# Will this change to a Trainium2 kernel pass its check?

The kernel runs 4 model parts in a row (aimv2, gmlpb, mamba370, rnnt) on the 8 cores of one Trainium2 chip. It is written with Tile and Bass and kept as a source tree under src/, which a build step joins into one file. The check builds it, runs it in the instruction-level simulator with the race detector on, and compares the outputs with a reference. The source before the change passes.

## The change

~~~diff
--- a/src/aimv2/attention.py
+++ b/src/aimv2/attention.py
@@ -22,37 +22,50 @@
     def exp(self):
         self.p, self.pt = self.env.tile("att_p"), self.env.tile("att_pt")
         self.env.nc.scalar.activation(out=self.p[:], in_=self.s[:, :T], func=ACT.Exp, bias=self.bias, accum_out=self.total)
-    def turn(self, h):
-        nc, self.ps = self.env.nc, self.env.bank(self.t_banks[h], [128, 8, 128], BF16)
-        for j in range(HALF):
-            nc.tensor.transpose(out=self.ps[:, j, :], in_=self.p[:, 128 * (HALF * h + j) : 128 * (HALF * h + j + 1)], identity=self.env.consts.ident[:])
-        (nc.vector.tensor_copy if h else nc.scalar.copy)(out=self.pt[:, HALF * h : HALF * h + HALF, :], in_=self.ps[:, :HALF, :])
+    def turn(self):
+        nc, self.ps = self.env.nc, [self.env.bank(b, [128, 8, 128], BF16) for b in self.t_banks]
+        for h, ps in enumerate(self.ps):
+            for j in range(HALF):
+                nc.tensor.transpose(out=ps[:, j, :], in_=self.p[:, 128 * (HALF * h + j) : 128 * (HALF * h + j + 1)], identity=self.env.consts.ident[:])
+            nc.vector.tensor_copy(out=self.pt[:, HALF * h : HALF * h + HALF, :], in_=ps[:, :HALF, :])
     def values(self):
-        nc, self.o = self.env.nc, self.env.tile("att_o")
-        o = self.ps[:, HALF : HALF + 2, :].rearrange("p a b -> p (a b)").bitcast(F32)
+        nc = self.env.nc
+        self.acc = self.ps[1][:, HALF : HALF + 2, :].rearrange("p a b -> p (a b)").bitcast(F32)
         for j in range(TILES):
-            nc.tensor.matmul(o, self.pt[:, j, :], self.qkv.v[:, j, :], start=j == 0, stop=j == TILES - 1)
-        nc.vector.reciprocal(out=self.inv, in_=self.total)
-        nc.vector.tensor_scalar(out=self.o[:], in0=o, scalar1=self.inv, scalar2=None, op0=ALU.mult)
+            nc.tensor.matmul(self.acc, self.pt[:, j, :], self.qkv.v[:, j, :], start=j == 0, stop=j == TILES - 1)
+    def inverse(self):
+        self.env.nc.vector.reciprocal(out=self.inv, in_=self.total)
+    def divide(self):
+        self.o = self.env.tile("att_o")
+        self.env.nc.scalar.activation(out=self.o[:], in_=self.acc, func=ACT.Copy, scale=self.inv)
+    def turn_back(self, bank):
+        self.back = bank[:, HALF + 2, :]
+        self.env.nc.tensor.transpose(out=self.back, in_=self.o[:], identity=self.env.consts.ident[:])
     def emit(self):
-        ps = self.ps[:, HALF + 2, :]
-        self.env.nc.tensor.transpose(out=ps, in_=self.o[:], identity=self.env.consts.ident[:])
-        self.env.nc.scalar.copy(out=self.out, in_=ps.rearrange("p (c n) -> p c n", c=self.out.shape[1]))
+        self.env.nc.scalar.copy(out=self.out, in_=self.back.rearrange("p (c n) -> p c n", c=self.out.shape[1]))
 def pipelined(env, qkv, mix, tiles):
     blocks = [Block(env, qkv, mix, i, 3 * (n % 2), (6, 7)) for n, i in enumerate(tiles)]
-    blocks[0].scores()
-    blocks[0].top_of_row()
+    for b in blocks[:2]:
+        b.scores()
+        b.top_of_row()
+    blocks[0].exp()
+    qkv.finish()
     for n, b in enumerate(blocks):
-        b.exp()
         if n + 1 < len(blocks):
-            blocks[n + 1].scores()
-            blocks[n + 1].top_of_row()
+            blocks[n + 1].exp()
+        b.turn()
+        if n:
+            blocks[n - 1].turn_back(b.ps[0])
+        if n + 2 < len(blocks):
+            blocks[n + 2].scores()
+            blocks[n + 2].top_of_row()
+        b.values()
+        b.inverse()
         if n:
             blocks[n - 1].emit()
-        b.turn(0)
-        b.turn(1)
-        b.values()
-    blocks[-1].emit()
+        b.divide()
+    b.turn_back(b.ps[1])
+    b.emit()
 def in_background(env, qkv, mix, tiles):
     for i in tiles:
         b = Block(env, qkv, mix, i, 4, (7, 7))
@@ -61,11 +74,13 @@
         yield
         b.exp()
         yield
-        b.turn(0)
-        b.turn(1)
+        b.turn()
         yield
         b.values()
+        b.inverse()
+        b.divide()
         yield
+        b.turn_back(b.ps[1])
         b.emit()
         yield
 
--- a/src/aimv2/norm_in.py
+++ b/src/aimv2/norm_in.py
@@ -31,9 +31,9 @@
     def turn(self):
         self.ps = []
         for xn in self.xn:
-            ps = self.banks.tile([128, DK, 128], BF16)
+            ps, dims = self.banks.tile([128, DK, 128], BF16), xn[:].rearrange("t (p k) -> t k p", k=DK)
             for k in range(DK):
-                self.env.nc.tensor.transpose(out=ps[:, k, :], in_=xn[:, 128 * k : 128 * k + 128], identity=self.env.consts.ident[:])
+                self.env.nc.tensor.transpose(out=ps[:, k, :], in_=dims[:, k, :], identity=self.env.consts.ident[:])
             self.ps.append(ps)
     def store(self, pair):
         for j, ps in enumerate(self.ps):
@@ -45,17 +45,20 @@
         warm(env, 14)
         for n in range(pairs):
             self.squares(n)
+            qkv.store()
             if n:
                 self.store(n - 1)
             self.scale(n)
             self.turn()
-            if n == 0:
+            if n == 1:
                 qkv.fold()
             if n < 2:
                 warm(env, 5)
             qkv.after_pair(n - 1)
         self.store(pairs - 1)
+        qkv.store()
         qkv.after_pair(pairs - 1)
+        qkv.store()
 def own_x(env, part):
     xo, x, pid = env.tile(f"x_own_{part}"), env.ins["aimv2_x"], env.pid
     for at, n, base in {"ab": ((0, A, 0), (A, B, B0)), "c": ((0, C, C0),)}[part]:
--- a/src/aimv2/plan.py
+++ b/src/aimv2/plan.py
@@ -6,6 +6,8 @@
         "x": Buf([128, 1024], BF16, "start", "a_norm", 10),
         "xn": Buf([128, 1024], BF16, "a_norm", "a_norm", 4),
         "x_sq": Buf([128, 1024], BF16, "a_norm", "a_norm", 2),
+        "g_a16": Buf([128, DK], BF16, "start", "a_norm"),
+        "g_a": Buf([128, DK], F32, "start", "a_norm"),
         "x_rs": Buf([128, 2], F32, "start", "a_norm", 4),
         "hT": Buf([128, DK, T], BF16, "a_norm", "a_oproj"),
         "w_qkv": Buf([128, 3, DK, E], BF16, "start", "a_oproj"),
@@ -47,5 +49,5 @@
         }
         for half in range(2):
             b[f"y0_{part}{half}"] = Buf([n, 512], BF16, "g_in" if part == "ab" else "r_in", "end")
-    return b | vectors.bufs("aimv2", 16, "start", "a_norm", "m_in")
+    return b | vectors.bufs("aimv2", 8, "start", "a_att", "m_in")
 
--- a/src/aimv2/qkv.py
+++ b/src/aimv2/qkv.py
@@ -1,21 +1,29 @@
 from src.aimv2.config import DK, E, SCALE
 from src.common.env import ACT, ALU
 class Qkv:
-    def __init__(self, env, vec):
-        self.env, self.vec = env, vec
+    def __init__(self, env):
+        self.env, self.waiting = env, []
         self.hT, self.w = env.tile("hT"), env.tile("w_qkv")
         self.qT, self.kT, self.v = (env.tile(n) for n in ("qT", "kT", "v"))
         self.banks = env.banks([2, 3, 4, 5])
     def load(self, key):
-        self.env.stream.load(self.w[:, "qkv".index(key)], self.env.ins[f"aimv2_w_{key}"].rearrange("(k p) e -> p k e", p=128))
+        self.env.stream.load(self.w[:, "qkv".index(key)], self.env.ins[f"aimv2_w_{key}"].rearrange("(p k) e -> p k e", k=DK))
+    def load_gain(self):
+        self.gain16, self.gain = self.env.tile("g_a16"), self.env.tile("g_a")
+        self.env.stream.load(self.gain16[:], self.env.ins["aimv2_g_a"].rearrange("(p k) -> p k", k=DK))
     def fold(self):
+        self.env.nc.vector.tensor_copy(out=self.gain[:], in_=self.gain16[:])
         for k in range(DK):
-            self.env.nc.vector.tensor_scalar(out=self.w[:, :, k, :], in0=self.w[:, :, k, :], scalar1=self.vec.col("g_a", k), scalar2=None, op0=ALU.mult)
+            self.env.nc.vector.tensor_scalar(out=self.w[:, :, k, :], in0=self.w[:, :, k, :], scalar1=self.gain[:, k : k + 1], scalar2=None, op0=ALU.mult)
     def project(self, j, t0, n):
         nc, ps, dst = self.env.nc, self.banks.tile([128, 512]), (self.qT, self.kT)[j]
         for k in range(DK):
             nc.tensor.matmul(ps[:, :n], self.w[:, j, k, :], self.hT[:, k, t0 : t0 + n], start=k == 0, stop=k == DK - 1)
-        nc.scalar.activation(out=dst[:, t0 : t0 + n], in_=ps[:, :n], func=ACT.Copy, scale=1.0 if j else SCALE)
+        self.waiting.append((dst[:, t0 : t0 + n], ps[:, :n], 1.0 if j else SCALE))
+    def store(self):
+        for out, ps, scale in self.waiting:
+            self.env.nc.scalar.activation(out=out, in_=ps, func=ACT.Copy, scale=scale)
+        self.waiting = []
     def value(self, tiles):
         nc, ps = self.env.nc, self.banks.tile([128, 4, E])
         for c, i in enumerate(tiles):
@@ -26,15 +34,17 @@
         if pair == 1:
             self.project(1, 0, 512)
         if pair == 2:
-            self.value(range(4))
             self.project(0, 0, 512)
         if pair == 3:
             self.project(1, 512, 512)
         if pair == 4:
             self.project(1, 1024, 256)
-            self.project(0, 512, 256)
-            self.value(range(4, 8))
-            self.value(range(8, 10))
+    def finish(self):
+        for tiles in (range(4), range(4, 8), range(8, 10)):
+            self.value(tiles)
+        self.project(0, 512, 256)
+        self.store()
     def query_c(self):
         self.project(0, 768, 512)
+        self.store()
 
--- a/src/aimv2/stages.py
+++ b/src/aimv2/stages.py
@@ -11,16 +11,17 @@
 class Aimv2:
     def __init__(self, env):
         self.env, ins = env, env.ins
-        self.vec = Vectors(env, "aimv2", [("g_a", ins["aimv2_g_a"], 128), ("g_m", ins["aimv2_g_m"], 128)])
-        self.qkv, self.mlp = Qkv(env, self.vec), Mlp(env)
+        self.vec = Vectors(env, "aimv2", [("g_m", ins["aimv2_g_m"], 128)])
+        self.qkv, self.mlp = Qkv(env), Mlp(env)
     def attend(self):
         env, qkv = self.env, self.qkv
         norm = NormIn(env, qkv)
         norm.load([0, 1])
-        self.vec.load()
-        for key, tiles in (("k", (2, 3)), ("v", (4, 5)), ("q", (6, 7, 8, 9))):
+        qkv.load_gain()
+        for key, tiles in (("k", (2, 3)), ("q", (4, 5)), ("v", (6, 7, 8, 9))):
             qkv.load(key)
             norm.load(tiles)
+        self.vec.load()
         env.load_pid()
         own = {"ab": own_x(env, "ab")}
         self.mlp.load_up(0, 1)
@@ -28,9 +29,9 @@
         env.stream.load(self.w_o[:], env.ins["aimv2_w_o"].rearrange("(k p) d -> p k d", p=128))
         own["c"] = own_x(env, "c")
         self.mlp.load_up(1, 3)
-        self.vec.turn(7)
         norm.run()
         pipelined(env, qkv, self.mix, PARTS["ab"][1])
+        self.vec.turn(7)
         self.xT = {"ab": own_xT(env, "ab", own["ab"], 6), "c": own_xT(env, "c", own["c"], 7)}
     def cross(self):
         env, got = self.env, self.env.tile("got_ab")
~~~

## Review

The diff rewrites the block pipeline in src/aimv2/attention.py and moves stores in Qkv. In attention.py from its first line: which PSUM banks do scores and the transposed tiles use, and where do bias, total and inv live?

~~~text
$ cat -n src/aimv2/attention.py | sed -n '1,75p'
1	from src.aimv2.config import CHUNKS, E, T, TILES
2	from src.common.arena import BF16, F32
3	from src.common.env import ACT, ALU, AX
4	from src.common.tokens import A, B0, C0
5	HALF = TILES // 2
6	def owner_view(mix, tile):
7	    t0 = 128 * tile
8	    n, col, t0 = (64, 0, t0) if t0 < B0 else (32, A, t0 - B0) if t0 < C0 else (64, 0, t0 - C0)
9	    return mix[:, t0 // n : (t0 + 128) // n, col : col + n]
10	class Block:
11	    def __init__(self, env, qkv, mix, i, s_bank, t_banks):
12	        self.env, self.qkv, self.i, self.out = env, qkv, i, owner_view(mix, i)
13	        self.s_bank, self.t_banks = s_bank, t_banks
14	    def scores(self):
15	        env, nc, qkv = self.env, self.env.nc, self.qkv
16	        self.s, st = env.bank(self.s_bank, [128, 1536]), env.tile("att_s")
17	        self.bias, self.total, self.inv = (st[:, j : j + 1] for j in range(3))
18	        for t0, n in CHUNKS:
19	            nc.tensor.matmul(self.s[:, t0 : t0 + n], qkv.qT[:, 128 * self.i : 128 * self.i + 128], qkv.kT[:, t0 : t0 + n], start=True, stop=True)
20	    def top_of_row(self):
21	        self.env.nc.vector.tensor_reduce(out=self.bias, in_=self.s[:, :T], axis=AX.X, op=ALU.max, negate=True)
22	    def exp(self):
23	        self.p, self.pt = self.env.tile("att_p"), self.env.tile("att_pt")
24	        self.env.nc.scalar.activation(out=self.p[:], in_=self.s[:, :T], func=ACT.Exp, bias=self.bias, accum_out=self.total)
25	    def turn(self, h):
26	        nc, self.ps = self.env.nc, self.env.bank(self.t_banks[h], [128, 8, 128], BF16)
27	        for j in range(HALF):
28	            nc.tensor.transpose(out=self.ps[:, j, :], in_=self.p[:, 128 * (HALF * h + j) : 128 * (HALF * h + j + 1)], identity=self.env.consts.ident[:])
29	        (nc.vector.tensor_copy if h else nc.scalar.copy)(out=self.pt[:, HALF * h : HALF * h + HALF, :], in_=self.ps[:, :HALF, :])
30	    def values(self):
31	        nc, self.o = self.env.nc, self.env.tile("att_o")
32	        o = self.ps[:, HALF : HALF + 2, :].rearrange("p a b -> p (a b)").bitcast(F32)
33	        for j in range(TILES):
34	            nc.tensor.matmul(o, self.pt[:, j, :], self.qkv.v[:, j, :], start=j == 0, stop=j == TILES - 1)
35	        nc.vector.reciprocal(out=self.inv, in_=self.total)
36	        nc.vector.tensor_scalar(out=self.o[:], in0=o, scalar1=self.inv, scalar2=None, op0=ALU.mult)
37	    def emit(self):
38	        ps = self.ps[:, HALF + 2, :]
39	        self.env.nc.tensor.transpose(out=ps, in_=self.o[:], identity=self.env.consts.ident[:])
40	        self.env.nc.scalar.copy(out=self.out, in_=ps.rearrange("p (c n) -> p c n", c=self.out.shape[1]))
41	def pipelined(env, qkv, mix, tiles):
42	    blocks = [Block(env, qkv, mix, i, 3 * (n % 2), (6, 7)) for n, i in enumerate(tiles)]
43	    blocks[0].scores()
44	    blocks[0].top_of_row()
45	    for n, b in enumerate(blocks):
46	        b.exp()
47	        if n + 1 < len(blocks):
48	            blocks[n + 1].scores()
49	            blocks[n + 1].top_of_row()
50	        if n:
51	            blocks[n - 1].emit()
52	        b.turn(0)
53	        b.turn(1)
54	        b.values()
55	    blocks[-1].emit()
56	def in_background(env, qkv, mix, tiles):
57	    for i in tiles:
58	        b = Block(env, qkv, mix, i, 4, (7, 7))
59	        b.scores()
60	        b.top_of_row()
61	        yield
62	        b.exp()
63	        yield
64	        b.turn(0)
65	        b.turn(1)
66	        yield
67	        b.values()
68	        yield
69	        b.emit()
70	        yield
~~~

Scores take env.bank with 1536 columns, at bank 0 or 3 in pipelined() and at bank 4 in in_background, which passes (7, 7) as t_banks. The storage of bias, total and inv is the tile att_s. How does src/common/env.py define env.bank, env.banks and env.tile?

~~~text
$ cat -n src/common/env.py | sed -n '1,70p'
1	from contextlib import ExitStack
2	from concourse import mybir
3	from src.common.arena import Arena, Banks
4	ALU, ACT, AX = mybir.AluOpType, mybir.ActivationFunctionType, mybir.AxisListType
5	class Env:
6	    def __init__(self, tc, ins, outs, stages, bufs):
7	        self.tc, self.nc, self.ins, self.outs = tc, tc.nc, ins, outs
8	        self.stack, self.plan = ExitStack(), (stages, bufs)
9	    def __enter__(self):
10	        self.arena = Arena(self, *self.plan)
11	        self.tile, self.bank = self.arena.tile, self.arena.bank
12	        return self
13	    def load_pid(self):
14	        self.pid = self.nc.sync.partition_id()
15	    def __exit__(self, *exc):
16	        return self.stack.__exit__(*exc)
17	    def pool(self, name):
18	        return self.stack.enter_context(self.tc.sbuf_pool(name=name, bufs=1))
19	    def psum_pool(self, name):
20	        return self.stack.enter_context(self.tc.psum_pool(name=name, bufs=1))
21	    def banks(self, banks):
22	        return Banks(self.arena, banks)
~~~

env.bank and env.tile are methods of Arena and env.banks gives a Banks object, so the lines of env.py did not show what happens to a displaced tile. From line 3 of env.py, how does src/common/arena.py place a bank and rotate the bufs of an SBUF tile?

~~~text
$ cat -n src/common/arena.py | sed -n '1,80p'
1	from dataclasses import dataclass
2	from math import prod
3	from concourse import mybir
4	BF16, F32 = mybir.dt.bfloat16, mybir.dt.float32
5	LIMIT, BANK = 206 * 1024, 2048
6	@dataclass
7	class Buf:
8	    shape: list
9	    dtype: object
10	    born: str
11	    dies: str
12	    slots: int = 1
13	    @property
14	    def bytes(self):
15	        size = prod(self.shape[1:]) * (2 if self.dtype == BF16 else 4)
16	        return (size + 31) // 32 * 32 * self.slots
17	def place(bufs, stages):
18	    at, done = {}, []
19	    for name, b in sorted(bufs.items(), key=lambda kv: (-kv[1].bytes, kv[0])):
20	        lo, hi = stages.index(b.born), stages.index(b.dies)
21	        assert lo <= hi, name
22	        off = 0
23	        for o, size, l, h in sorted(done):
24	            if l <= hi and lo <= h and o < off + b.bytes and off < o + size:
25	                off = o + size
26	        at[name] = off
27	        done.append((off, b.bytes, lo, hi))
28	    top = max(o + s for o, s, _, _ in done)
29	    assert top <= LIMIT, f"SBUF plan needs {top} of {LIMIT} bytes"
30	    return at
31	class Arena:
32	    def __init__(self, env, stages, bufs):
33	        self.bufs, self.at, self.count = bufs, place(bufs, stages), {}
34	        self.sbuf, self.psum = env.pool("arena"), env.psum_pool("banks")
35	    def tile(self, name, shape=None):
36	        b, n = self.bufs[name], self.count.get(name, 0)
37	        self.count[name] = n + 1
38	        off = self.at[name] + b.bytes // b.slots * (n % b.slots)
39	        return self.sbuf.tile(list(shape or b.shape), b.dtype, offset=off, name=f"{name}_{n}")
40	    def bank(self, i, shape, dtype=F32):
41	        n = self.count[i] = self.count.get(i, 0) + 1
42	        return self.psum.tile(list(shape), dtype, offset=BANK * i, name=f"bank{i}_{n}")
43	class Banks:
44	    def __init__(self, arena, banks):
45	        self.arena, self.banks, self.n = arena, list(banks), 0
46	    def tile(self, shape, dtype=F32):
47	        self.n += 1
48	        return self.arena.bank(self.banks[(self.n - 1) % len(self.banks)], shape, dtype)
~~~

The arena.py lines 40 to 48 showed fixed PSUM offsets and round robin; a three-bank scores tile at bank 3 overlaps banks 3, 4 and 5, which Qkv also uses, and finish() is issued before exp of block 1. Open hazards: that overlap, (7, 7) double tile, att_s and att_o slots, SBUF placement. Where do the docs handle overlap and release of tiles with an offset?

~~~text
$ grep -rnE 'overlap|def release|deadlock|offset: int|offset=' docs
(library or docs, not printed)
~~~

How many slots does src/aimv2/plan.py give att_s, att_p, att_pt and att_o?

~~~text
$ cat -n src/aimv2/plan.py | sed -n '1,54p'
1	from src.aimv2.config import DK, E, HEADS, HT, LOADS, PARTS, T, TILES
2	from src.common import vectors
3	from src.common.arena import BF16, F32, Buf
4	def bufs():
5	    b = {
6	        "x": Buf([128, 1024], BF16, "start", "a_norm", 10),
7	        "xn": Buf([128, 1024], BF16, "a_norm", "a_norm", 4),
8	        "x_sq": Buf([128, 1024], BF16, "a_norm", "a_norm", 2),
9	        "x_rs": Buf([128, 2], F32, "start", "a_norm", 4),
10	        "hT": Buf([128, DK, T], BF16, "a_norm", "a_oproj"),
11	        "w_qkv": Buf([128, 3, DK, E], BF16, "start", "a_oproj"),
12	        "qT": Buf([128, T], BF16, "a_qkv", "m_in"),
13	        "kT": Buf([128, T], BF16, "a_qkv", "m_in"),
14	        "v": Buf([128, TILES, E], BF16, "a_qkv", "m_in"),
15	        "att_p": Buf([128, T], BF16, "a_att", "m_in", 2),
16	        "att_pt": Buf([128, TILES, 128], BF16, "a_att", "m_in", 2),
17	        "att_s": Buf([128, 4], F32, "a_att", "m_in", 4),
18	        "att_o": Buf([128, E], BF16, "a_att", "m_in", 2),
19	        "w_o": Buf([128, HEADS, 1024], BF16, "a_norm", "m_in"),
20	        "w_dn0": Buf([128, HT, 512], BF16, "a_qkv", "a_mlp"),
21	        "w_dn1": Buf([128, HT, 512], BF16, "m_out", "end"),
22	        "hid_ab": Buf([128, HT, 96], BF16, "a_mlp", "end"),
23	        "act_ab": Buf([128, 2, 96], F32, "a_mlp", "a_mlp", 3),
24	        "w_guC": Buf([128, 2, DK, 352], BF16, "m_mix", "r_mlp"),
25	        "w_dnC": Buf([128, 3, 1024], BF16, "m_mix", "end"),
26	        "h2_c_all": Buf([128, DK, 512], BF16, "m_mix", "r_mlp"),
27	        "act_c": Buf([128, 512], F32, "r_rec", "end", 2),
28	        "hid_c": Buf([128, 3, 512], BF16, "r_in", "end"),
29	        "part_c": Buf([128, 8, DK, 64], BF16, "r_mlp", "end"),
30	        "sums_c": Buf([128, 8, DK, 64], BF16, "r_mlp", "end"),
31	    }
32	    for i, (_, n) in enumerate(LOADS):
33	        b[f"w_gu{i}"] = Buf([128, 2, DK, 128 * n], BF16, "a_norm", "a_mlp")
34	    for part, att, o, up, end in (("ab", "a_att", "a_oproj", "a_mlp", "end"), ("c", "a_oproj", "m_in", "m_mix", "end")):
35	        n = PARTS[part][0]
36	        b |= {
37	            f"x_own_{part}": Buf([n, 1024], BF16, "a_norm", "a_att"),
38	            f"xT_{part}": Buf([128, DK, n], BF16, "a_att", up),
39	            f"mix_{part}": Buf([128, HEADS, n], BF16, att, up),
40	            f"got_{part}": Buf([128, HEADS, n], BF16, o, up),
41	            f"x2_{part}": Buf([128, DK, n], F32, o, end),
42	            f"xg_{part}": Buf([128, DK, n], BF16, o, up),
43	            f"sq_{part}": Buf([128, DK, n], BF16, o, up),
44	            f"rs_{part}": Buf([128, n], F32, o, up),
45	            f"h2_{part}": Buf([128, DK, n], BF16, o, up),
46	            f"y0T_{part}": Buf([128, DK, n], BF16, "a_mlp" if part == "ab" else "r_mlp", end),
47	        }
48	        for half in range(2):
49	            b[f"y0_{part}{half}"] = Buf([n, 512], BF16, "g_in" if part == "ab" else "r_in", "end")
50	    return b | vectors.bufs("aimv2", 16, "start", "a_norm", "m_in")
~~~

The grep pointed to docs/trainium-docs/programming-models/02-tile.md lines 48 to 65, which describe tiles with an offset; plan.py gives att_p, att_pt and att_o two slots and att_s four. What do those lines say of a first write over an overlapped tile, and of an access to the older tile issued afterwards, as exp of block 1 after finish()?

~~~text
$ cat -n docs/trainium-docs/programming-models/02-tile.md | sed -n '26,76p'
(library or docs, not printed)
~~~

Line 48 of 02-tile.md showed that a first write waits for the last use of each tile written earlier on its bytes; it makes no exception for uses issued later. Whether exp of block 1, issued after finish(), can still run first depends on reordering. Does src/ set a schedule mode, which banks do NormIn and Qkv hold, and where are query_c() and pipelined() called?

~~~text
$ grep -rnE 'schedul|TileContext|priority|env\.banks\(|env\.bank\(|in_background|pipelined\(|query_c|PARTS =|CHUNKS =|^    "ab"' src
src/main.py:2:from src.schedule import run
src/aimv2/stages.py:1:from src.aimv2.attention import in_background, pipelined
src/aimv2/stages.py:33:        pipelined(env, qkv, self.mix, PARTS["ab"][1])
src/aimv2/stages.py:38:        self.qkv.query_c()
src/aimv2/stages.py:40:        env.background.add("c", in_background(env, self.qkv, mix_c, PARTS["c"][1]))
src/aimv2/config.py:6:CHUNKS = [(0, 512), (512, 512), (1024, 256)]
src/aimv2/config.py:8:PARTS = {"ab": (A + B, range(0, 6)), "c": (C, range(6, 10))}
src/aimv2/norm_in.py:12:        self.env, self.qkv, self.banks = env, qkv, env.banks([0, 1])
src/aimv2/norm_in.py:66:    ps = env.bank(bank, [128, DK, rows], BF16)
src/aimv2/mlp.py:28:        env, nc, banks = self.env, self.env.nc, self.env.banks([0, 1, 2])
src/aimv2/mlp.py:43:        nc, acc = self.env.nc, self.env.bank(bank, [128, 4, N])
src/aimv2/mlp_tp.py:25:            ps = [env.bank(b, [128, CORES, C]) for b in (4, 5)]
src/aimv2/mlp_tp.py:33:        banks, part = env.banks([5, 6]), env.tile("part_c")
src/aimv2/mlp_tp.py:43:        ps = env.bank(4, [128, DK, C])
src/aimv2/attention.py:16:        self.s, st = env.bank(self.s_bank, [128, 1536]), env.tile("att_s")
src/aimv2/attention.py:26:        nc, self.ps = self.env.nc, self.env.bank(self.t_banks[h], [128, 8, 128], BF16)
src/aimv2/attention.py:41:def pipelined(env, qkv, mix, tiles):
src/aimv2/attention.py:56:def in_background(env, qkv, mix, tiles):
src/aimv2/qkv.py:8:        self.banks = env.banks([2, 3, 4, 5])
src/aimv2/qkv.py:38:    def query_c(self):
src/aimv2/emit.py:7:    ps, y = env.bank(bank, [n, 4, 128], BF16), env.tile(f"y0_{part}{half}")
src/aimv2/oproj.py:9:        ps = env.bank(bank, [128, DK // 2, n])
src/aimv2/oproj.py:19:    rms_scale(env, env.bank(rms_bank, [128, n])[:], sq[:], rs[:], x2[:], DK, D)
src/schedule.py:21:        with tc.manual_schedule(engines={E.PE, E.Activation, E.DVE, E.SP}):
src/common/warm.py:2:    ps = env.bank(bank, [128, 512])
src/common/vectors.py:18:        ps = self.env.bank(bank, [128, 128], BF16)
src/gmlpb/params.py:37:        ps = env.bank(3, [P, 4])
src/gmlpb/params.py:42:        ps = env.bank(2, [1, MY])
src/gmlpb/params.py:48:            ps = env.bank(2 + t % 2, [128, T], BF16)
src/gmlpb/stages.py:17:        for _ in layer_norm(env, env.banks([0, 1]), h[:], env.y0T[:, :DK, :], tmp, DK, D):
src/gmlpb/project.py:6:    nc, banks = env.nc, env.banks([0, 1, 2, 3])
src/gmlpb/project.py:23:    nc, banks, u = env.nc, env.banks([0, 1, 2, 3]), env.tile("g_u")
src/gmlpb/out.py:10:    nc, y1, ps = env.nc, env.tile("y1"), env.bank(0, [N, D])
src/gmlpb/spatial.py:11:    accs = [(h, s0, n, at, env.bank(2 * h + j, [P, CORES, n])) for h in range(2) for j, (s0, n, at) in enumerate(((0, A, 0), (B0, B, A)))]
src/mamba370/mix.py:14:            ps, n = self.env.bank(6 + b % 2, [128, T]), T - 128 * b
src/mamba370/mix.py:23:            ps = self.env.bank(6 + b % 2, [128, 2, 128], BF16)
src/mamba370/mix.py:42:        accs = [env.bank(c, [128, T]) for c in range(2)]
src/mamba370/norm_in.py:14:        ps, t = env.bank(bank, [128, DK, A], BF16), env.tile(name)
src/mamba370/decay.py:10:        ps = self.env.bank(0, [128, TILES, MYH])
src/mamba370/decay.py:16:        nc, ps = self.env.nc, self.env.bank(bank, [128, T])
(51 lines in all)
~~~

Line 21 of src/schedule.py places PE, Activation, DVE and SP under manual_schedule; Qkv holds banks 2 to 5, NormIn banks 0 and 1. With slot waits as line 48 states, the case of scores for block 1 in banks 3 to 5 hangs on this mode. Which documentation lines define manual_schedule order and its effect on released slots?

~~~text
$ grep -rnE manual_schedule docs
(library or docs, not printed)
~~~

The grep pointed to lines 184 to 194 of docs/trainium-docs/programming-models/02-tile.md: each listed engine keeps the written order and waits are still added. What do those lines say happens when the written order makes engines wait on each other through a tile on shared bytes, as banks 3 to 5 may?

~~~text
$ cat -n docs/trainium-docs/programming-models/02-tile.md | sed -n '180,215p'
(library or docs, not printed)
~~~

The same hazard needs the other side: what does Qkv.value do with its bank and with which engine does it copy, and how many banks does after_pair draw from the pool of banks 2, 3, 4 and 5 before finish() starts?

~~~text
$ cat -n src/aimv2/qkv.py | sed -n '1,42p'
1	from src.aimv2.config import DK, E, SCALE
2	from src.common.env import ACT, ALU
3	class Qkv:
4	    def __init__(self, env, vec):
5	        self.env, self.vec = env, vec
6	        self.hT, self.w = env.tile("hT"), env.tile("w_qkv")
7	        self.qT, self.kT, self.v = (env.tile(n) for n in ("qT", "kT", "v"))
8	        self.banks = env.banks([2, 3, 4, 5])
9	    def load(self, key):
10	        self.env.stream.load(self.w[:, "qkv".index(key)], self.env.ins[f"aimv2_w_{key}"].rearrange("(k p) e -> p k e", p=128))
11	    def fold(self):
12	        for k in range(DK):
13	            self.env.nc.vector.tensor_scalar(out=self.w[:, :, k, :], in0=self.w[:, :, k, :], scalar1=self.vec.col("g_a", k), scalar2=None, op0=ALU.mult)
14	    def project(self, j, t0, n):
15	        nc, ps, dst = self.env.nc, self.banks.tile([128, 512]), (self.qT, self.kT)[j]
16	        for k in range(DK):
17	            nc.tensor.matmul(ps[:, :n], self.w[:, j, k, :], self.hT[:, k, t0 : t0 + n], start=k == 0, stop=k == DK - 1)
18	        nc.scalar.activation(out=dst[:, t0 : t0 + n], in_=ps[:, :n], func=ACT.Copy, scale=1.0 if j else SCALE)
19	    def value(self, tiles):
20	        nc, ps = self.env.nc, self.banks.tile([128, 4, E])
21	        for c, i in enumerate(tiles):
22	            for k in range(DK):
23	                nc.tensor.matmul(ps[:, c, :], self.hT[:, k, 128 * i : 128 * i + 128], self.w[:, 2, k, :], start=k == 0, stop=k == DK - 1)
24	        nc.vector.tensor_copy(out=self.v[:, tiles[0] : tiles[-1] + 1, :], in_=ps[:, : len(tiles)])
25	    def after_pair(self, pair):
26	        if pair == 1:
27	            self.project(1, 0, 512)
28	        if pair == 2:
29	            self.value(range(4))
30	            self.project(0, 0, 512)
31	        if pair == 3:
32	            self.project(1, 512, 512)
33	        if pair == 4:
34	            self.project(1, 1024, 256)
35	            self.project(0, 512, 256)
36	            self.value(range(4, 8))
37	            self.value(range(8, 10))
38	    def query_c(self):
39	        self.project(0, 768, 512)
~~~

Lines 184 to 206 of 02-tile.md keep the written order on each listed engine and name a deadlock at compile time for a pool slot whose release stands later on the engine that needs it; they do not discuss cycles over two engines. In qkv.py value() copies on DVE, and one bank each for pairs 1 to 4 gives banks 2, 3, 4, 5. Does the region in src/schedule.py enclose attend()?

~~~text
$ cat -n src/schedule.py | sed -n '1,45p'
1	from concourse import mybir
2	from src.aimv2 import plan as aimv2_plan
3	from src.aimv2.stages import Aimv2
4	from src.common import consts
5	from src.common.background import Background
6	from src.common.env import Env
7	from src.common.stream import Stream
8	from src.gmlpb import plan as gmlpb_plan
9	from src.gmlpb.stages import Gmlpb
10	from src.mamba370 import plan as mamba_plan
11	from src.mamba370.stages import Mamba
12	from src.rnnt import plan as rnnt_plan
13	from src.rnnt.stages import Rnnt
14	E = mybir.EngineType
15	STAGES = "start a_norm a_qkv a_att a_oproj a_mlp g_in g_spat g_out m_in m_mix m_out r_in r_rec r_mlp end".split()
16	def run(tc, ins, outs):
17	    bufs = consts.BUFS | aimv2_plan.bufs() | gmlpb_plan.bufs() | mamba_plan.bufs() | rnnt_plan.bufs()
18	    with Env(tc, ins, outs, STAGES, bufs) as env:
19	        env.stream, env.background = Stream(env), Background()
20	        bg = env.background
21	        with tc.manual_schedule(engines={E.PE, E.Activation, E.DVE, E.SP}):
22	            env.consts = consts.Consts(env)
23	            aimv2, gmlpb, mamba, rnnt = Aimv2(env), Gmlpb(env), Mamba(env), Rnnt(env)
24	            aimv2.attend()
25	            aimv2.cross()
26	            aimv2.mlp.load_up(3, 6)
27	            gmlpb.prm.load()
28	            gmlpb.prm.load_pos()
29	            aimv2.mlp.load_down(0)
30	            aimv2.feed_forward()
31	            mamba.prm.load()
32	            gmlpb.enter(aimv2.first_rows)
33	            bg("c", 5)
34	            gmlpb.prm.load_out()
35	            gmlpb.project()
36	            bg.add("m", mamba.prm.prepare())
37	            bg("c", 5)
38	            bg("m", 4)
39	            gmlpb.spatial()
40	            rnnt.prm.load()
41	            mamba.prm.load_out()
42	            bg.finish("m")
43	            bg("c", 5)
44	            gmlpb.finish()
45	            mamba.enter()
~~~

Line 21 of schedule.py encloses attend(), so PE and Activation keep their written order across finish() and exp of block 1. The diff also changes the arguments of vectors.bufs from 16 and a_norm to 8 and a_att. What do bufs() and turn() in src/common/vectors.py allocate?

~~~text
$ cat -n src/common/vectors.py | sed -n '1,40p'
1	from src.common.arena import BF16, F32, Buf
2	def bufs(name, n, born, turned, dies):
3	    return {f"{name}_rows": Buf([128, 128], BF16, born, turned), f"{name}_cols": Buf([128, n], F32, born, dies)}
4	class Vectors:
5	    def __init__(self, env, name, parts):
6	        self.env, self.parts, self.base, self.n = env, parts, {}, 0
7	        for key, ap, chunk in parts:
8	            self.base[key] = self.n
9	            self.n += ap.shape[0] // chunk
10	        self.rows, self.cols = env.tile(f"{name}_rows"), env.tile(f"{name}_cols")
11	        assert self.cols.shape[1] == self.n, (name, self.n)
12	        env.nc.gpsimd.memset(self.rows[:], 0.0)
13	    def load(self):
14	        for key, ap, chunk in self.parts:
15	            k = ap.shape[0] // chunk
16	            self.env.stream.load(self.rows[self.base[key] : self.base[key] + k, :chunk], ap.rearrange("(r c) -> r c", c=chunk))
17	    def turn(self, bank):
18	        ps = self.env.bank(bank, [128, 128], BF16)
19	        self.env.nc.tensor.transpose(out=ps[:], in_=self.rows[:], identity=self.env.consts.ident[:])
20	        self.env.nc.vector.tensor_copy(out=self.cols[:], in_=ps[:, : self.n])
21	    def col(self, key, i=0, rows=128):
22	        c = self.base[key] + i
23	        return self.cols[:rows, c : c + 1]
~~~

The vectors file shows a 256-byte rows tile (128 times 2 bytes) and cols of 4 bytes per column; whether the whole SBUF plan stays under its limit was not summed and stays open. The bank 7 transpose moves behind pipelined() on PE, and its copy on DVE. Does the crossing order of PE and Activation around bank 3 stop the build?

## Verdict

1. The change issues scores of blocks 0 and 1, then exp of block 0, then qkv.finish(), and only then exp of block 1. Scores of block 1 fill banks 3 to 5 (attention.py 16 and 42).
2. Before, the projections and values in banks 2 to 5 (qkv.py 8) were issued in after_pair before any scores, except the projection of query_c(), which comes after pipelined(); so written order was safe.
3. Now after_pair draws banks 2, 3, 4, 5 for pairs 1 to 4; finish() draws 2, 3, 4 for the values and 5 for project(0, 512, 256). The second value group, on PE, writes bank 3 and must wait for the last use of the scores tile, exp of block 1 (02-tile.md 48).
4. schedule.py 21 fixes written order on PE and Activation around attend(). Activation has the store of finish() ahead of that exp; the store needs the bank 5 matmuls, which PE has behind the bank 3 matmul. PE waits for Activation and Activation for PE: a cycle. This weighs most and fires.
5. Bank 2 waits for exp of block 0, issued earlier: closed.
6. With (7, 7), turn() finishes with the first tile before writing the second, and in_background uses ps[1] afterwards: closed by the diff.
7. Weights and gain both use the (p k) layout, matching the transposes in the diff. The SBUF total was not summed and stays open, at low weight, since the added tiles are small.

Forecast: deadlock.

## The check

~~~text
tile_stack_aimv2_gmlpb_mamba370_rnnt.py: 50 modules, 1519 lines
E   concourse.bass_interp.DeadlockException: Deadlock detected!
E   Tile bank3_3_454 (needed by I-455, InstMatmult from src/aimv2/qkv.py:31) is waiting for a slot of tag 'offset=6144 bytes=2048 bufs=1 align_bytes=32' of pool 'banks' (bufs=1); live tiles on the bytes of that tag's free slots: bank3_2_411.
E   If tiles on the same bytes must be live at the same time, give one of them other bytes, for example with offset= or a larger ring window.
Core 0 deadlocked waiting for tile slot bank3_3_454 (space=PSUM, bytes=262144, tag=Some("offset=6144 bytes=2048 bufs=1 align_bytes=32_banks_98")) in I-455
(cores stuck: [0]; every core's waits and its program are in check.log)
1 failed
~~~

## Finding the cause

The output names bank3_3_454, requested by the matmul of value() at qkv.py:31, waiting on live bank3_2_411, as the cycle said. A cure would take banks for finish() off 3 to 5. Over the whole of src/, which calls fix banks 6, 7, 0 and 1 by number before pipelined(), and what bank does warm use?

~~~text
$ grep -rnE 'own_xT\(|warm\(|\.turn\(|Banks\(|banks\(\[|oproj\(|\.banks\b' src
src/aimv2/stages.py:34:        self.vec.turn(7)
src/aimv2/stages.py:35:        self.xT = {"ab": own_xT(env, "ab", own["ab"], 6), "c": own_xT(env, "c", own["c"], 7)}
src/aimv2/stages.py:44:        self.x2, self.h2, first = oproj(env, "ab", self.w_o, got, self.xT["ab"], self.vec, [0, 1], 2)
src/aimv2/stages.py:63:        x2, h2, _ = oproj(env, "c", self.w_o, got, self.xT["c"], self.vec, [4, 5], 6)
src/aimv2/norm_in.py:12:        self.env, self.qkv, self.banks = env, qkv, env.banks([0, 1])
src/aimv2/norm_in.py:34:            ps, dims = self.banks.tile([128, DK, 128], BF16), xn[:].rearrange("t (p k) -> t k p", k=DK)
src/aimv2/norm_in.py:45:        warm(env, 14)
src/aimv2/norm_in.py:52:            self.turn()
src/aimv2/norm_in.py:56:                warm(env, 5)
src/aimv2/norm_in.py:67:def own_xT(env, part, xo, bank):
src/aimv2/mlp.py:28:        env, nc, banks = self.env, self.env.nc, self.env.banks([0, 1, 2])
src/aimv2/mlp_tp.py:33:        banks, part = env.banks([5, 6]), env.tile("part_c")
src/aimv2/attention.py:56:        b.turn()
src/aimv2/attention.py:77:        b.turn()
src/aimv2/qkv.py:8:        self.banks = env.banks([2, 3, 4, 5])
src/aimv2/qkv.py:19:        nc, ps, dst = self.env.nc, self.banks.tile([128, 512]), (self.qT, self.kT)[j]
src/aimv2/qkv.py:28:        nc, ps = self.env.nc, self.banks.tile([128, 4, E])
src/aimv2/oproj.py:4:def oproj(env, part, w_o, got, xT, vec, banks, rms_bank):
src/common/warm.py:1:def warm(env, n, bank=7):
src/common/arena.py:45:        self.arena, self.banks, self.n = arena, list(banks), 0
src/common/arena.py:48:        return self.arena.bank(self.banks[(self.n - 1) % len(self.banks)], shape, dtype)
src/common/env.py:22:        return Banks(self.arena, banks)
src/gmlpb/params.py:32:        vec.turn(2)
src/gmlpb/stages.py:17:        for _ in layer_norm(env, env.banks([0, 1]), h[:], env.y0T[:, :DK, :], tmp, DK, D):
src/gmlpb/project.py:6:    nc, banks = env.nc, env.banks([0, 1, 2, 3])
src/gmlpb/project.py:23:    nc, banks, u = env.nc, env.banks([0, 1, 2, 3]), env.tile("g_u")
src/mamba370/params.py:31:        vec.turn(3)
src/mamba370/project.py:7:        self.env, self.prm, self.h, self.banks = env, prm, h_all, env.banks([1, 2, 3])
src/mamba370/project.py:27:        nc, ps = self.env.nc, self.banks.tile([128, CORES, A])
src/rnnt/params.py:22:        self.vec.turn(3)
src/rnnt/mlp.py:5:    nc, col, banks, bg = env.nc, prm.vec.col, env.banks([0, 1, 2, 3]), env.background
~~~

The grep listed bank 7 as the default of warm, issued in NormIn.run(), and own_xT on banks 6 and 7 after pipelined(); NormIn rotates banks 0 and 1 before it. Bank 6, bank 7 and banks 0 and 1 after exp of block 0 are therefore candidates for finish(). Does this placement let the build order PE and Activation, and do the outputs match?

The message names bank3_3_454, needed by the value() matmul at qkv.py:31 inside finish(), while bank3_2_411, the scores tile of block 1, is still live. pipelined() now issues scores of blocks 0 and 1 before qkv.finish(), and exp of block 1, the last reader of that tile, after it. Qkv has drawn banks 2, 3, 4 and 5 once each, so the first value group takes bank 2 and the second takes bank 3. PE waits there for exp of block 1; Activation has the store of the last projection ahead of that exp, and the projection's matmuls stand on PE behind the blocked one. The line that set it off is qkv.finish() after the two early scores calls, with the banks of Qkv left at 2 to 5.

~~~diff
--- a/src/aimv2/qkv.py
+++ b/src/aimv2/qkv.py
@@ -40,10 +40,12 @@
         if pair == 4:
             self.project(1, 1024, 256)
     def finish(self):
+        early, self.banks = self.banks, self.env.banks([6, 7, 0, 1])
         for tiles in (range(4), range(4, 8), range(8, 10)):
             self.value(tiles)
         self.project(0, 512, 256)
         self.store()
+        self.banks = early
     def query_c(self):
         self.project(0, 768, 512)
         self.store()
~~~

The build likely orders every tile slot: finish() then waits at most for exp of block 0 and for earlier work on banks 6, 7, 0 and 1, all issued before it. The simulator run likely matches the reference, unless a further fault in the change, hidden so far by the deadlock, appears.

~~~text
tile_stack_aimv2_gmlpb_mamba370_rnnt.py: 50 modules, 1521 lines
Relative error of output 0 in the simulator: 3.546e-03
Relative error of output 1 in the simulator: 5.558e-03
Relative error of output 2 in the simulator: 7.279e-03
Relative error of output 3 in the simulator: 8.579e-03
1 passed
~~~

The fix was run again with one part left out at a time (lines of the changed kernel):
- src/aimv2/qkv.py:43: needed; without it: E   NameError: name 'early' is not defined
- src/aimv2/qkv.py:47: not needed, the check passes without it.

What is left of the fix, which passes:

~~~diff
--- a/src/aimv2/qkv.py
+++ b/src/aimv2/qkv.py
@@ -40,6 +40,7 @@
         if pair == 4:
             self.project(1, 1024, 256)
     def finish(self):
+        early, self.banks = self.banks, self.env.banks([6, 7, 0, 1])
         for tiles in (range(4), range(4, 8), range(8, 10)):
             self.value(tiles)
         self.project(0, 512, 256)
~~~

## Why

In src/aimv2/attention.py the changed pipelined() issues qkv.finish() between the scores of block 1, on banks 3 to 5, and the exp that reads them. The second value() group of finish() takes bank 3, so PE waits for that exp; Activation has the store of finish() ahead of it, and that store needs matmuls behind the waiting one on PE. The build stopped: bank3_3_454, needed at src/aimv2/qkv.py:31, waited while bank3_2_411 was live. With finish() on banks 6, 7, 0 and 1 the check passed; all four groups moved together, so the runs do not isolate the store's part in the cycle.

In these runs, the build deadlocked when Qkv groups stood between the scores on their bank and the exp reading them, and held when none did.

Read before the verdict: src/aimv2/attention.py:1-75, src/common/env.py:1-70, src/common/arena.py:1-80, src/aimv2/plan.py:1-54, docs/trainium-docs/programming-models/02-tile.md:26-76, docs/trainium-docs/programming-models/02-tile.md:180-215, src/aimv2/qkv.py:1-42, src/schedule.py:1-45, src/common/vectors.py:1-40.
